# Will this change to a Trainium2 kernel pass its check?

The kernel runs 3 model parts in a row (eva02, sana, gemma270) on the 8 cores of one Trainium2 chip. It is written with Tile and Bass and kept as a source tree under src/, which a build step joins into one file. The check builds it, runs it in the instruction-level simulator with the race detector on, and compares the outputs with a reference. The source before the change passes.

## The change

~~~diff
--- a/src/common/exchange.py
+++ b/src/common/exchange.py
@@ -22,8 +22,19 @@
         for _, route in self._arms():
             self._send(name, out, in_, route(1))
         self.cc.wait_inc(self.sem[name], PAIR_INC, acquire=[out])
+    def to_first(self, name, slot, in_):
+        for rank, route in self._arms():
+            if rank:
+                self._send(name, slot(rank), in_, route(rank))
+    def on_first(self, name, out):
+        for rank, route in self._arms():
+            if rank == 0:
+                core = route.__defaults__[1]
+                total = sum(bin(get_cc_xor_peer_info(core + r, r).peer_dma_mask).count("1") for r in range(1, 8))
+                self.cc.wait_inc(self.sem[name], total, acquire=[out])
+                yield core
 def buffers(t):
     return [t[n][:] for n in ("all_a", "all_b", "own", "h2T_par", "stat_par", "part_in", "every", "h2T_s_par", "part_s_in", "x_in", "x2_all", "parts")]
-def opened(tc, t):
-    return tc.collective(replica_groups=GROUPS, shared_outs=buffers(t), sems=len(NAMES))
+def opened(tc, t, rows):
+    return tc.collective(replica_groups=GROUPS, shared_outs=buffers(t) + [r[:, :] for r in rows], sems=len(NAMES))
 
--- /dev/null
+++ b/src/common/outputs.py
@@ -0,0 +1,13 @@
+from src.common.ops import BF16
+class Gathered:
+    def __init__(self, env, name, tile, width, out):
+        self.env, self.name, self.tile, self.width, self.out = env, name, tile, width, out
+        self.rows = env.nc.dram_tensor(name + "_rows", [1024, width], BF16)
+    def send(self, ex):
+        ex.to_first(self.name, lambda rank: self.rows[rank * 128:rank * 128 + 128, :], self.tile[:, 0:self.width])
+    def store(self, ex):
+        nc = self.env.nc
+        for _ in ex.on_first(self.name, self.rows[:, :]):
+            nc.gpsimd.dma_start(out=self.out[0:128, :], in_=self.tile[:, 0:self.width])
+            nc.gpsimd.dma_start(out=self.out[128:1024, :], in_=self.rows[128:1024, :])
+
--- a/src/common/stream.py
+++ b/src/common/stream.py
@@ -53,7 +53,12 @@
         self.pump(s)
     def settle(self):
         self.credit = {n: (None, 0) for n in self.credit}
-def rows(src, k, cols=None):
+def by_rows(src, k0, k1, pick=lambda v: v, cols=None, step=1):
     src = src[:, :] if cols is None else src[:, cols]
-    return src.rearrange("(k p) c -> p k c", k=k)
+    out = []
+    for k in range(k0, k1, step):
+        n = min(step, k1 - k)
+        part = src[k * 128:(k + n) * 128, :].rearrange("(k p) c -> p k c", k=n)
+        out.append((lambda v, a=k - k0, b=k - k0 + n: pick(v)[:, a:b], part))
+    return out
 
--- a/src/eva02/attention.py
+++ b/src/eva02/attention.py
@@ -42,15 +42,23 @@
     s.pe.wait(*pr.turned[Q, 1])
     mx.prepare(0)
     mix.open(0, mx.read[0] + mx.read[1])
+    warm(7, 3)
     rows = mx.rows(0, 6)
     warm(7, 4)
-    end = mix.chunk(0, 2, rows + [pr.read["val", 1]], between=lambda r: mx.unit(4 + r // 2, r % 2, 3))
+    s.pe.wait(*pr.read["val", 1])
+    def between(r):
+        mx.unit(4 + r // 2, r % 2, 3)
+        if r < 2:
+            warm(4, 2)
+    end = mix.chunk(0, 2, rows, between)
     mx.prepare(1)
+    s.pe.wait(*mix.s_read[0][0])
+    warm(0, 4)
     mix.open(1, [])
     rows = mx.rows(1, 6)
     warm(7, 4)
     mix.divide(0, 2, end, on_act=False)
-    end = mix.chunk(1, 3, rows)
+    end = mix.chunk(1, 3, rows, between=lambda r: warm(7, 2) if r < 2 else None)
     for i in range(2):
         s.hold(*mix.s_read[i][0], env.arena.pairs[i])
     mix.divide(1, 3, end, on_act=True)
--- a/src/eva02/gate.py
+++ b/src/eva02/gate.py
@@ -1,65 +1,37 @@
 from src.common.ops import FN, MULT
-OWN = {(i, j): (4, 5, 6, 7, 2, 3)[2 * j + i] for i in range(2) for j in range(3)}
-PAR = {(i, j): (0, 1, 4, 5, 6, 7)[2 * j + i] for i in range(2) for j in range(3)}
-class Gate:
-    def __init__(self, env, s, t):
-        self.env, self.s, self.t, self.nc, self.ar = env, s, t, env.nc, env.arena
-        self.silu, self.hid, self.read, self.n = {}, {}, {}, 0
-    def _open(self, banks, i, j):
-        for w in self.read.get(banks[i, j], []):
-            self.s.pe.wait(*w)
-        key, cols = ("e_b_gate", "e_b_up")[i], slice(j * 448, j * 448 + 448)
-        self.env.rows.open(self.env.consts.ones, self.ar.bank(banks[i, j])[:, 0:448], key, cols)
-    def _product(self, banks, src, k, i, j):
-        w = self.loads[k][1][:, i, j * 448:j * 448 + 448]
-        v = self.nc.tensor.matmul(self.ar.bank(banks[i, j])[:, 0:448], src[:, k, :], w, start=False, stop=k == 7)
-        return self.s.pe.sig(v) if k == 7 else v
-    def chunk(self, tile, banks, j, done):
-        nc, s, t, n = self.nc, self.s, self.t, self.n
-        self.n += 1
-        gate, up = banks[0, j], banks[1, j]
+ORDER = (((0, 0), 2), ((0, 1), 3), ((1, 0), 0), ((1, 1), 1), ((0, 2), 2), ((1, 2), 3))
+def run(env, s, t):
+    nc, ar, c = env.nc, env.arena, env.consts
+    loads, silu, hid, read, last = {}, {}, {}, {}, {}
+    for n, ((tile, j), pair) in enumerate(ORDER):
+        src, banks, done = t[("h2T", "h2T_par")[tile]], (2 * pair, 2 * pair + 1), []
+        if j not in loads:
+            loads[j] = [env.stream.take(s) for _ in range(2)]
+        for w in read.get(pair, []):
+            s.pe.wait(*w)
+        for i in range(2):
+            env.rows.open(c.ones, ar.bank(banks[i])[:, 0:448], ("e_b_gate", "e_b_up")[i], slice(j * 448, j * 448 + 448))
+        for i in range(2):
+            for k in range(8):
+                v = nc.tensor.matmul(ar.bank(banks[i])[:, 0:448], src[:, k, :], loads[j][i][1][:, k, :], start=False, stop=k == 7)
+            done.append(s.pe.sig(v))
+            if tile:
+                env.stream.give(s, loads[j][i][0], done[i])
         out = t["hid"][:, tile, j * 448:j * 448 + 448]
         s.act.wait(s.pe, done[0])
         if n > 2:
-            s.act.wait(s.dve, self.hid[n - 3])
-        self.silu[n] = s.act.sig(nc.scalar.activation(out=t["silu"][:, n % 3], in_=self.ar.bank(gate)[:, 0:448], func=FN.Silu))
+            s.act.wait(s.dve, hid[n - 3])
+        silu[n] = s.act.sig(nc.scalar.activation(out=t["silu"][:, n % 3], in_=ar.bank(banks[0])[:, 0:448], func=FN.Silu))
         s.dve.wait(s.pe, done[1])
-        s.dve.wait(s.act, self.silu[n])
-        self.hid[n] = s.dve.sig(nc.vector.tensor_tensor(out=out, in0=self.ar.bank(up)[:, 0:448], in1=t["silu"][:, n % 3], op=MULT))
-        s.dve.wait(s.dve, self.hid[n])
-        self.last = s.dve.sig(nc.vector.bn_stats(out=t["stat"][:, tile, 6 * j:6 * j + 6], in_=out))
-        self.read[gate], self.read[up] = [(s.act, self.silu[n])], [(s.dve, self.hid[n])]
-    def own(self):
-        done = {}
-        self.loads = [None] * 8
-        for i, j in OWN:
-            self._open(OWN, i, j)
-        for k in range(8):
-            self.loads[k] = self.env.stream.take(self.s)
-            for j in range(3):
-                for i in range(2):
-                    done[i, j] = self._product(OWN, self.t["h2T"], k, i, j)
-        for j in range(3):
-            self.chunk(0, OWN, j, (done[0, j], done[1, j]))
-    def partner(self):
-        for j in range(3):
-            done = []
-            for i in range(2):
-                self._open(PAR, i, j)
-                for k in range(8):
-                    p = self._product(PAR, self.t["h2T_par"], k, i, j)
-                done.append(p)
-            self.chunk(1, PAR, j, done)
-        for n, _ in self.loads:
-            self.env.stream.give(self.s, n, p)
-def run(env, s, t):
-    gate, s0 = Gate(env, s, t), env.arena.pairs
-    gate.own()
-    gate.partner()
-    s.hold(s.dve, gate.last, t["stat"], t["hid"])
-    for pair, banks in ((0, (0, 1)), (1, (2, 3)), (2, (4, 5)), (3, (6, 7))):
-        for b in banks:
-            s.hold(*gate.read[b][0], s0[pair])
-    env.nc.scalar.preload_act_table_set("abs_reciprocal_sqrt_and_small")
-    s.uses(t["h2T"], t["h2T_par"], t["silu"], env.consts.half, env.rows.tile)
+        s.dve.wait(s.act, silu[n])
+        hid[n] = s.dve.sig(nc.vector.tensor_tensor(out=out, in0=ar.bank(banks[1])[:, 0:448], in1=t["silu"][:, n % 3], op=MULT))
+        s.dve.wait(s.dve, hid[n])
+        stat = s.dve.sig(nc.vector.bn_stats(out=t["stat"][:, tile, 6 * j:6 * j + 6], in_=out))
+        read[pair] = last[pair] = [(s.act, silu[n]), (s.dve, hid[n])]
+    for pair, readers in last.items():
+        for r in readers:
+            s.hold(*r, ar.pairs[pair])
+    s.hold(s.dve, stat, t["stat"], t["hid"])
+    nc.scalar.preload_act_table_set("abs_reciprocal_sqrt_and_small")
+    s.uses(t["h2T"], t["h2T_par"], t["silu"], c.half, env.rows.tile)
 
--- a/src/eva02/loads.py
+++ b/src/eva02/loads.py
@@ -1,12 +1,13 @@
-from src.common.stream import Load, rows
+from src.common.stream import Load, by_rows
 def loads(g):
-    out = [Load((3, 8, 128), [(lambda v, i=i: v[:, i], rows(g(n), 8)) for i, n in enumerate(("w_q", "w_k", "w_v"))])]
-    for k0, n in ((0, 3), (3, 3), (6, 2)):
-        out.append(Load((n, 1024), [(lambda v: v, rows(g("w_o")[k0 * 128:(k0 + n) * 128, :], n))]))
-    for k in range(8):
-        out.append(Load((2, 1344), [(lambda v, i=i: v[:, i], g(n)[k * 128:k * 128 + 128, :]) for i, n in enumerate(("w_gate", "w_up"))]))
+    qkv = [part for i, n in enumerate(("w_q", "w_k", "w_v")) for part in by_rows(g(n), 0, 8, lambda v, i=i: v[:, i], step=8)]
+    out = [Load((3, 8, 128), qkv)]
+    for a, b in ((0, 3), (3, 6), (6, 8)):
+        out.append(Load((b - a, 1024), by_rows(g("w_o"), a, b)))
+    for j in range(3):
+        out += [Load((8, 448), by_rows(g(n), 0, 8, cols=slice(j * 448, j * 448 + 448), step=2)) for n in ("w_gate", "w_up")]
     for u in range(3):
-        out.append(Load((3, 1024), [(lambda v: v, rows(g("w_down")[u * 384:(u + 1) * 384, :], 3))]))
+        out.append(Load((3, 1024), by_rows(g("w_down"), 3 * u, 3 * u + 3)))
     w = g("w_down")
     out.append(Load((2, 1024), [(lambda v: v[:, 0], w[1152:1280, :]), (lambda v: v[0:64, 1], w[1280:1344, :])]))
     return out
--- a/src/gemma270/layer.py
+++ b/src/gemma270/layer.py
@@ -1,7 +1,7 @@
 from src.gemma270 import attend, leave, mlp, project
-def run(env, t, ex, out):
-    pairs, section = env.arena.pairs, env.lanes.section
-    with section("g_attention") as s:
+def attention_section(env, t, ex):
+    pairs = env.arena.pairs
+    with env.lanes.section("g_attention") as s:
         h = project.first_norm(env, s, t)
         sq = project.products(env, s, t, h)
         ready = project.turned(env, s, t, sq)
@@ -15,6 +15,8 @@
         s.uses(*(t[x] for x in names.split()), env.vec_a.cols, env.consts.half, env.consts.small, *pairs)
     ex.gather("x2", t["x2_all"][:], t["x2_g"][:].rearrange("p k b -> p (k b)"))
     env.stream.settle()
+def mlp_sections(env, t, ex, out):
+    pairs, section = env.arena.pairs, env.lanes.section
     with section("g_mlp") as s:
         n = mlp.norm(env, s, t)
         mlp.down(env, s, t, mlp.gate_up(env, s, t, n))
--- a/src/gemma270/loads.py
+++ b/src/gemma270/loads.py
@@ -1,13 +1,13 @@
-from src.common.stream import Load, rows
+from src.common.stream import Load, by_rows
 KEY_TILES = ((0, 0, 9), (0, 9, 17), (1, 0, 9), (1, 9, 17))
 def keys(g, i):
     b, t0, t1 = KEY_TILES[i]
     return [Load((t1 - t0, 256), [(lambda v: v, g("k_past")[b, 0].rearrange("(p t) e -> p t e", p=128)[:, t0:t1, :])])]
 def weights(g):
-    out = [Load((3, 1024), [(lambda v: v, rows(g("w_q")[0:384, :], 3))]), Load((2, 1024), [(lambda v: v, rows(g("w_q")[384:640, :], 2))])]
-    out.append(Load((2, 5, 256), [(lambda v, i=i: v[:, i], rows(g(n), 5)) for i, n in enumerate(("w_k", "w_v"))]))
-    out += [Load((n, 640), [(lambda v: v, rows(g("w_o")[k * 128:(k + n) * 128, :], n))]) for k, n in ((0, 5), (5, 3))]
-    out.append(Load((2, 5, 256), [(lambda v, i=i: v[:, i], rows(g(n), 5)) for i, n in enumerate(("w_gate", "w_up"))]))
-    out.append(Load((2, 640), [(lambda v: v, rows(g("w_down"), 2))]))
+    out = [Load((n, 1024), by_rows(g("w_q"), k, k + n)) for k, n in ((0, 3), (3, 2))]
+    out.append(Load((2, 5, 256), [x for i, n in enumerate(("w_k", "w_v")) for x in by_rows(g(n), 0, 5, lambda v, i=i: v[:, i], step=5)]))
+    out += [Load((n, 640), by_rows(g("w_o"), k, k + n, step=2)) for k, n in ((0, 5), (5, 3))]
+    out.append(Load((2, 5, 256), [x for i, n in enumerate(("w_gate", "w_up")) for x in by_rows(g(n), 0, 5, lambda v, i=i: v[:, i], step=5)]))
+    out.append(Load((2, 640), by_rows(g("w_down"), 0, 2, step=2)))
     return out
 
--- a/src/sana/layer.py
+++ b/src/sana/layer.py
@@ -17,16 +17,18 @@
     s.hold(*x3, t["x3"])
     s.uses(*(t[n] for n in ("xh_s", "hT_s", "every", "qT", "bd", "mix_s", "mixT", "rden", "y")))
     s.uses(env.consts.half, env.vec_b.cols, env.rows.tile, *env.arena.pairs)
-def run(env, t, ex, loads):
-    section, nc = env.lanes.section, env.nc
-    with section("s_enter") as s:
+def enter_section(env, t, ex, loads):
+    with env.lanes.section("s_enter") as s:
         enter.run(env, s, t, hidden.down_own(env, s, t, loads))
     ex.gather("states", t["every"][:], t["state"][:])
     env.stream.settle()
-    with section("s_attention") as s:
+def attention_section(env, t, ex):
+    with env.lanes.section("s_attention") as s:
         attention(env, s, t)
     ex.to_partner("h2_s", t["h2T_s_par"][:], t["h2T_s"][:])
     env.stream.settle()
+def mlp_sections(env, t, ex):
+    section, nc = env.lanes.section, env.nc
     with section("s_up") as s:
         nc.scalar.preload_act_table_set("gelu_apprx_tanh_and_others")
         up, down = [], []
--- a/src/sana/loads.py
+++ b/src/sana/loads.py
@@ -1,13 +1,13 @@
-from src.common.stream import Load, rows
-def three(w, k0, n=3):
-    return Load((n, 1152), [(lambda v: v, rows(w[k0 * 128:(k0 + n) * 128, :], n))])
+from src.common.stream import Load, by_rows
+def three(w, u):
+    return Load((3, 1152), by_rows(w, 3 * u, 3 * u + 3))
 def loads(g):
-    out = [three(g(n), 3 * u) for n in ("w_k", "w_v", "w_q", "w_o") for u in range(3)]
+    out = [three(g(n), u) for n in ("w_k", "w_v", "w_q", "w_o") for u in range(3)]
     for k in range(0, 9, 2):
         n = min(2, 9 - k)
-        out.append(Load((n, 1440), [(lambda v: v, rows(g("w_mup")[k * 128:(k + n) * 128, :], n))]))
-    out += [three(g("w_mdown"), 3 * u) for u in range(3)]
+        out.append(Load((n, 1440), by_rows(g("w_mup"), k, k + n)))
+    out += [three(g("w_mdown"), u) for u in range(3)]
     w = g("w_mdown")
-    out.append(Load((3, 1152), [(lambda v: v[:, 0:2], rows(w[1152:1408, :], 2)), (lambda v: v[0:32, 2], w[1408:1440, :])]))
+    out.append(Load((3, 1152), by_rows(w, 9, 11) + [(lambda v: v[0:32, 2], w[1408:1440, :])]))
     return out
 
--- a/src/schedule.py
+++ b/src/schedule.py
@@ -1,5 +1,5 @@
 from src.common import exchange
-from src.common.ops import BF16, GROUPS
+from src.common.outputs import Gathered
 from src.eva02 import layer as eva02_layer
 from src.eva02 import loads as eva02_loads
 from src.eva02 import plan as eva02_plan
@@ -12,9 +12,9 @@
 def add_loads(env):
     e, s, g = (lambda n: env.ins["eva02_" + n]), (lambda n: env.ins["sana_" + n]), (lambda n: env.ins["gemma270_" + n])
     eva, sana, st = eva02_loads.loads(e), sana_loads.loads(s), env.stream
-    st.add(eva[:12])
+    st.add(eva[:10])
     st.add(gemma_loads.keys(g, 0))
-    st.add(eva[12:])
+    st.add(eva[10:])
     st.add(gemma_loads.keys(g, 1))
     st.add(sana[:9])
     st.add(gemma_loads.keys(g, 2))
@@ -25,17 +25,16 @@
 def run(env, outs):
     add_loads(env)
     t = env.arena.place_all(eva02_plan.PLAN | sana_plan.PLAN | gemma_plan.plan())
-    with exchange.opened(env.tc, t) as cc:
+    y0, y1 = (Gathered(env, f"y{i}", t[n], w, outs[i]) for i, (n, w) in enumerate((("y", 1024), ("y1", 1152))))
+    with exchange.opened(env.tc, t, [y0.rows, y1.rows]) as cc:
         ex = exchange.Exchange(env.tc, cc)
-        loads = eva02_layer.run(env, t, ex)
-        sana_layer.run(env, t, ex, loads)
-        gemma_layer.run(env, t, ex, outs[2])
-    store(env, t, outs)
-def store(env, t, outs):
-    for name, src, out, width in (("y0_all", "y", outs[0], 1024), ("y1_all", "y1", outs[1], 1152)):
-        rows = env.nc.dram_tensor(name, [1024, width], BF16)
-        with env.tc.collective(replica_groups=GROUPS, shared_outs=[rows[:, :]], sems=1) as cc:
-            inc = cc.remote_dma_broadcast_einops(rows[:, :].rearrange("(r p) f -> r p f", p=128), t[src][:, 0:width], remote_sem=cc.sems[0], repeat="R p f -> S R p f")
-            cc.wait_inc(cc.sems[0], inc, acquire=[rows[:, :]])
-        env.nc.sync.dma_start(out=out[:, :], in_=rows[:, :])
+        sana_layer.enter_section(env, t, ex, eva02_layer.run(env, t, ex))
+        y0.send(ex)
+        sana_layer.attention_section(env, t, ex)
+        y0.store(ex)
+        sana_layer.mlp_sections(env, t, ex)
+        y1.send(ex)
+        gemma_layer.attention_section(env, t, ex)
+        y1.store(ex)
+        gemma_layer.mlp_sections(env, t, ex, outs[2])
 
~~~

## Review

Which files make up src/, among them the files behind exchange, stream, gate and schedule?

~~~text
$ wc -l src/*
    1 src/NAME
  206 src/build.py
   26 src/common/arena.py
   28 src/common/consts.py
   23 src/common/env.py
   28 src/common/exchange.py
   45 src/common/lanes.py
   24 src/common/norm.py
    6 src/common/ops.py
   16 src/common/rowbias.py
   58 src/common/stream.py
   31 src/common/turn.py
   35 src/common/vectors.py
    7 src/common/warm.py
   58 src/eva02/attention.py
   64 src/eva02/gate.py
   76 src/eva02/hidden.py
   29 src/eva02/layer.py
   12 src/eva02/loads.py
   73 src/eva02/mixing.py
   41 src/eva02/mlp_in.py
   49 src/eva02/own_norm.py
   37 src/eva02/plan.py
   58 src/eva02/project.py
   41 src/eva02/scores.py
   62 src/gemma270/attend.py
   27 src/gemma270/cache.py
   28 src/gemma270/hand.py
   26 src/gemma270/layer.py
   28 src/gemma270/leave.py
   12 src/gemma270/loads.py
   63 src/gemma270/mlp.py
   26 src/gemma270/plan.py
   49 src/gemma270/project.py
   16 src/gemma270/rms.py
   17 src/main.py
   73 src/sana/attend.py
   71 src/sana/enter.py
   62 src/sana/layer.py
   12 src/sana/loads.py
   68 src/sana/mlp.py
   21 src/sana/plan.py
   40 src/schedule.py
 1773 total
~~~

The listing showed 43 files, with src/common/exchange.py at 28 lines and src/common/stream.py at 58. How does exchange.py name its semaphores, route its sends and wait on them?

~~~text
$ cat -n src/common/exchange.py | sed -n '1,28p'
1	from concourse import mybir
2	from concourse.replica_groups import get_cc_xor_peer_info
3	from src.common.ops import GROUPS
4	NAMES = ("h_a", "h_b", "mix", "h2", "stats", "part", "states", "h2_s", "part_s", "tokens", "x2", "parts", "y0", "y1")
5	PAIR_INC = 16
6	class Exchange:
7	    def __init__(self, tc, cc):
8	        self.tc, self.cc, self.sem = tc, cc, dict(zip(NAMES, cc.sems))
9	    def gather(self, name, out, in_, pattern="R p f -> S p R f"):
10	        inc = self.cc.remote_dma_broadcast_einops(out, in_, remote_sem=self.sem[name], repeat=pattern)
11	        self.cc.wait_inc(self.sem[name], inc, acquire=[out])
12	    def swap(self, name, out, in_, pattern="R P S F -> S P R F"):
13	        inc = self.cc.remote_dma_broadcast_einops(out, in_, remote_sem=self.sem[name], rearrange=pattern)
14	        self.cc.wait_inc(self.sem[name], inc, acquire=[out])
15	    def _arms(self):
16	        for arm in self.tc.SwitchCoreId([mybir.EngineType.Pool]):
17	            core = arm.logical % 128
18	            yield core % 8, lambda x, arm=arm, core=core: get_cc_xor_peer_info(core, x, node_id_4=arm.node_id_4)
19	    def _send(self, name, out, in_, peer):
20	        self.cc.remote_dma(out, in_, remote_sem=self.sem[name], pid=peer.peer_pid, routing_id=peer.peer_routing_id, dma_engine_mask=peer.peer_dma_mask)
21	    def to_partner(self, name, out, in_):
22	        for _, route in self._arms():
23	            self._send(name, out, in_, route(1))
24	        self.cc.wait_inc(self.sem[name], PAIR_INC, acquire=[out])
25	def buffers(t):
26	    return [t[n][:] for n in ("all_a", "all_b", "own", "h2T_par", "stat_par", "part_in", "every", "h2T_s_par", "part_s_in", "x_in", "x2_all", "parts")]
27	def opened(tc, t):
28	    return tc.collective(replica_groups=GROUPS, shared_outs=buffers(t), sems=len(NAMES))
~~~

How does the load stream allot its slots, credits and readers, and what does the helper rows return before the change?

~~~text
$ cat -n src/common/stream.py | sed -n '1,58p'
1	from src.common.arena import BF16, SLOTS, SLOT
2	class Load:
3	    def __init__(self, shape, parts):
4	        self.shape, self.parts = shape, parts
5	class Stream:
6	    def __init__(self, tc, arena):
7	        self.nc, self.arena = tc.nc, arena
8	        self.filled = [tc.alloc_semaphore(f"filled{i}") for i in range(SLOTS)]
9	        self.level = [0] * SLOTS
10	        self.slots = [arena.place(f"slot{i}", [128, SLOT // 2], BF16, "ring", i * SLOT) for i in range(SLOTS)]
11	        self.loads, self.issued, self.taken, self.credit, self.target = [], 0, 0, {}, {}
12	    def add(self, loads):
13	        self.loads += loads
14	    def slot(self, n):
15	        return self.slots[n % SLOTS]
16	    def view(self, n):
17	        shape = self.loads[n].shape
18	        size = 1
19	        for d in shape:
20	            size *= d
21	        flat = self.slot(n)[:, 0:size]
22	        if len(shape) == 1:
23	            return flat
24	        names = " ".join("abc"[:len(shape)])
25	        return flat.rearrange(f"p ({names}) -> p {names}", **dict(zip("abc", shape)))
26	    def pump(self, s, upto=None, after=None):
27	        if after:
28	            self.nc.sync.wait_ge(after[0].sem, after[1])
29	        while self.issued < min(upto or len(self.loads), len(self.loads)):
30	            n = self.issued
31	            if n >= SLOTS:
32	                if n - SLOTS not in self.credit:
33	                    return
34	                lane, count = self.credit[n - SLOTS]
35	                if lane is not None:
36	                    self.nc.sync.wait_ge(lane.sem, count)
37	            view = self.view(n)
38	            for pick, src in self.loads[n].parts:
39	                self.nc.sync.dma_start(out=pick(view), in_=src).then_inc(self.filled[n % SLOTS], 16)
40	                self.level[n % SLOTS] += 16
41	            self.target[n] = self.level[n % SLOTS]
42	            s.uses(self.slot(n))
43	            self.issued += 1
44	    def take(self, s):
45	        n = self.taken
46	        self.taken += 1
47	        s.pe.wait_dma(self.filled[n % SLOTS], self.target[n])
48	        s.late.append((self.slot(n), lambda: n in self.credit))
49	        return n, self.view(n)
50	    def give(self, s, n, count):
51	        self.credit[n] = (s.pe, count)
52	        s.hold(s.pe, count, self.slot(n))
53	        self.pump(s)
54	    def settle(self):
55	        self.credit = {n: (None, 0) for n in self.credit}
56	def rows(src, k, cols=None):
57	    src = src[:, :] if cols is None else src[:, cols]
58	    return src.rearrange("(k p) c -> p k c", k=k)
~~~

stream.py places each slot at i * SLOT with a pitch set in arena.py, takes by n % SLOTS, and gives each slot back by credit; exchange.py names y0 and y1 in line 4. Do SLOT and SLOTS in arena.py fit a load of shape (8, 448), which is 3584 elements?

~~~text
$ cat -n src/common/arena.py | sed -n '1,26p'
1	from concourse import mybir
2	F32, BF16 = mybir.dt.float32, mybir.dt.bfloat16
3	SLOT, SLOTS = 7168, 14
4	SIZES = {"consts": 5120, "rows": 5120, "cache": 34816, "land": 19200, "work": 48128, "ring": SLOTS * SLOT}
5	REGIONS, TOTAL = {}, 0
6	for _name, _size in SIZES.items():
7	    REGIONS[_name] = (TOTAL, _size)
8	    TOTAL += _size
9	class Arena:
10	    def __init__(self, nc, ctx):
11	        self.nc, self.base = nc, -(-nc.sbuf_base // 64) * 64
12	        ctx.enter_context(nc.sbuf_tensor("arena", [128, TOTAL + 64], mybir.dt.uint8))
13	        self.pairs = [ctx.enter_context(nc.psum_tensor(f"pair{i}", [128, 1024], F32)) for i in range(4)]
14	    def place(self, name, shape, dtype, region, at):
15	        size = mybir.dt.size(dtype)
16	        for n in shape[1:]:
17	            size *= n
18	        start, length = REGIONS[region]
19	        assert at % 32 == 0 and at + size <= length, (name, region, at, size, length)
20	        return self.nc.alloc_sbuf_tensor_at(name, shape, dtype, offset=self.base + start + at)
21	    def place_all(self, plan):
22	        return {n: self.place(n, *p) for n, p in plan.items()}
23	    def bank(self, i):
24	        return self.pairs[i // 2][:, i % 2 * 512:i % 2 * 512 + 512]
25	    def bank16(self, i):
26	        return self.bank(i).bitcast(BF16)
~~~

The hazards are slot size and ring order, lost reader waits on PSUM pairs, source tile y or y1 overwritten while a send still reads it, and y0 and y1 increment totals. The change adds warm-ups in src/eva02/attention.py, moves the wait for val 1 and adds a wait on s_read. In which order do the mixing chunks, prepare calls and divides stand in the whole file before the change?

~~~text
$ cat -n src/eva02/attention.py | sed -n '1,58p'
1	from src.common.warm import spin
2	from src.eva02.mixing import Mixing
3	from src.eva02.project import K, Q, V, Projections
4	from src.eva02.scores import Maxima
5	from src.gemma270 import cache
6	def run(env, s, t):
7	    pr, mx, mix = Projections(env, s, t), Maxima(env, s, t), Mixing(env, s, t)
8	    warm = lambda bank, n: spin(env.nc, s, env.arena, bank, env.consts.ident, t["raw"][:, K, 0:512], n, [])
9	    for u in ((K, 0), (K, 1), (Q, 0)):
10	        pr.matmuls(u, range(4))
11	    for u in ((K, 0), (K, 1), (Q, 0)):
12	        pr.finish(u, range(4, 8))
13	    pr.turn((K, 0))
14	    pr.turn((K, 1))
15	    env.stream.pump(s, 14, after=(s.pe, pr.last))
16	    pr.matmuls((V, 0), range(4))
17	    pr.turn((Q, 0))
18	    pr.finish((V, 0), range(4, 8))
19	    pr.matmuls((Q, 1), range(4))
20	    for u in ((K, 0), (K, 1), (Q, 0)):
21	        s.pe.wait(*pr.turned[u])
22	    mx.unit(0, 0, 0, [pr.read[K, 1]])
23	    mx.unit(0, 1, 1, [pr.read[V, 0], pr.read[Q, 0]])
24	    pr.finish((Q, 1), range(4, 8))
25	    mx.unit(1, 0, 0)
26	    pr.matmuls((V, 1), range(4))
27	    pr.turn((Q, 1), on_pool=True)
28	    mx.unit(1, 1, 1)
29	    pr.finish((V, 1), range(4, 8))
30	    env.stream.give(s, pr.load, pr.last)
31	    cache.load_values(env, s, t, s.pe, pr.last)
32	    mx.unit(2, 0, 0)
33	    pr.values(0, 6, pr.free[6])
34	    mx.unit(2, 1, 1)
35	    pr.values(1, 4, [pr.read[V, 1], pr.read[Q, 1]])
36	    s.pe.wait(*pr.free[7][0])
37	    mx.unit(3, 0, 0)
38	    warm(7, 3)
39	    mx.unit(3, 1, 1)
40	    warm(7, 4)
41	    mx.read[3] = [pr.read["val", 0]]
42	    s.pe.wait(*pr.turned[Q, 1])
43	    mx.prepare(0)
44	    mix.open(0, mx.read[0] + mx.read[1])
45	    rows = mx.rows(0, 6)
46	    warm(7, 4)
47	    end = mix.chunk(0, 2, rows + [pr.read["val", 1]], between=lambda r: mx.unit(4 + r // 2, r % 2, 3))
48	    mx.prepare(1)
49	    mix.open(1, [])
50	    rows = mx.rows(1, 6)
51	    warm(7, 4)
52	    mix.divide(0, 2, end, on_act=False)
53	    end = mix.chunk(1, 3, rows)
54	    for i in range(2):
55	        s.hold(*mix.s_read[i][0], env.arena.pairs[i])
56	    mix.divide(1, 3, end, on_act=True)
57	    names = ("all_a", "all_b", "raw", "trig", "turn_a", "turn_b", "qk", "val", "probs", "m_row", "max_part", "max_neg", "max_t", "recip", "mix")
58	    s.uses(*(t[n] for n in names), env.consts.half, env.vec_a.cols)
~~~

The attention change puts warm-ups and waits around mix.open and mix.chunk, one of them a wait on mix.s_read. What does src/eva02/mixing.py set s_read to, when, and what does chunk do with its waits and between arguments?

~~~text
$ cat -n src/eva02/mixing.py | sed -n '1,73p'
1	from src.common.ops import FN, MULT
2	ROWS = [slice(0, 64), slice(64, 128)]
3	PROBS = 6
4	class Mixing:
5	    def __init__(self, env, s, t):
6	        self.s, self.t, self.nc, self.ar, self.c = s, t, env.nc, env.arena, env.consts
7	        self.n, self.s_read, self.p_read, self.rec_read = 0, [[], []], [None] * PROBS, []
8	    def open(self, ch, waits):
9	        for w in waits:
10	            self.s.pe.wait(*w)
11	        self.ahead = [self._dots(ch, r) for r in range(2)]
12	    def chunk(self, ch, out_pair, waits, between=None):
13	        for w in waits:
14	            self.s.pe.wait(*w)
15	        exps = []
16	        for r in range(9):
17	            if r < 8:
18	                exps.append(self._scores(ch, r))
19	                if between:
20	                    between(r)
21	            if r > 0:
22	                self._products(r - 1, out_pair, exps[r - 1])
23	        return self.s.pe.n
24	    def _dots(self, ch, r):
25	        k, c5 = self.n % 2, slice(ch * 512, ch * 512 + 512)
26	        self.n += 1
27	        for w in self.s_read[k]:
28	            self.s.pe.wait(*w)
29	        for h in range(2):
30	            qk = self.t["qk"]
31	            self.nc.tensor.matmul(self.ar.pairs[k][:, h * 512:h * 512 + 512], qk[ROWS[h], 1, r * 128:r * 128 + 128], qk[ROWS[h], 0, c5], start=True, stop=False)
32	        return k, (self.n - 1) % PROBS
33	    def _scores(self, ch, r):
34	        nc, s, t = self.nc, self.s, self.t
35	        k, slot = self.ahead[r] if r < 2 else self._dots(ch, r)
36	        c5 = slice(ch * 512, ch * 512 + 512)
37	        for h in range(2):
38	            one = slice(h * 64, h * 64 + 1)
39	            v = nc.tensor.matmul(self.ar.pairs[k][:, h * 512:h * 512 + 512], self.c.ones[one, :], t["m_row"][one, c5], start=False, stop=True)
40	        p = s.pe.sig(v)
41	        if self.p_read[slot]:
42	            s.act.wait(*self.p_read[slot])
43	        s.act.wait(s.pe, p)
44	        a = s.act.sig(nc.scalar.activation(out=t["probs"][:, slot].rearrange("p h c -> p (h c)"), in_=self.ar.pairs[k][:, :], func=FN.Exp, scale=0.125))
45	        self.s_read[k] = [(s.act, a)]
46	        return slot, a
47	    def _products(self, r, out_pair, exp):
48	        nc, s, t = self.nc, self.s, self.t
49	        slot, a = exp
50	        s.pe.wait(s.act, a)
51	        for b in range(2):
52	            for h in range(2):
53	                lhs = self.c.ones[:, 0:64] if b else t["val"][:, r, h * 64:h * 64 + 64]
54	                v = nc.tensor.matmul(self.ar.pairs[out_pair][ROWS[h], b * 512:b * 512 + 512], lhs, t["probs"][:, slot, h, :], start=r == 0, stop=r == 7)
55	        self.p_read[slot] = (s.pe, s.pe.sig(v))
56	    def divide(self, ch, out_pair, ready, on_act):
57	        nc, s, t, rec = self.nc, self.s, self.t, self.t["recip"]
58	        o = self.ar.pairs[out_pair]
59	        if on_act:
60	            for w in self.rec_read:
61	                s.act.wait(*w)
62	            s.act.wait(s.pe, ready)
63	            a = s.act.sig(nc.scalar.activation(out=rec[:], in_=o[:, 512:1024], func=FN.Ln))
64	            s.act.wait(s.act, a)
65	            a = s.act.sig(nc.scalar.activation(out=rec[:], in_=rec[:], func=FN.Exp, scale=-1.0))
66	            s.dve.wait(s.act, a)
67	        else:
68	            s.dve.wait(s.pe, ready)
69	            a = s.dve.sig(nc.vector.reciprocal(out=rec[:], in_=o[:, 512:1024]))
70	            s.dve.wait(s.dve, a)
71	        n = s.dve.sig(nc.vector.tensor_tensor(out=t["mix"][:, ch * 4:ch * 4 + 4, :].rearrange("p a b -> p (a b)"), in0=o[:, 0:512], in1=rec[:], op=MULT))
72	        self.rec_read = [(s.dve, n)]
73	        s.hold(s.dve, n, o)
~~~

A load of 3584 bf16 elements takes 7168 bytes, equal to SLOT in arena.py line 3; mixing.py line 45 sets s_read and lines 19 to 22 run between(0) and between(1) before _products(0). Which PSUM banks do unit, prepare and rows in scores.py use?

~~~text
$ cat -n src/eva02/scores.py | sed -n '1,41p'
1	from src.common.ops import MAX, MULT, X
2	ROWS = [slice(0, 64), slice(64, 128)]
3	class Maxima:
4	    def __init__(self, env, s, t):
5	        self.s, self.t, self.nc, self.ar, self.c = s, t, env.nc, env.arena, env.consts
6	        self.read = {}
7	    def unit(self, i, half, pair, free=()):
8	        nc, s, qk, banks = self.nc, self.s, self.t["qk"], self.ar.pairs[pair]
9	        for w in list(free) + self.read.get(pair, []):
10	            s.pe.wait(*w)
11	        for h in range(2):
12	            r = ROWS[h]
13	            v = nc.tensor.matmul(banks[:, h * 512:h * 512 + 512], qk[r, 0, i * 128:i * 128 + 128], qk[r, 1, half * 512:half * 512 + 512], start=True, stop=True)
14	        p = s.pe.sig(v)
15	        s.dve.wait(s.pe, p)
16	        n = s.dve.sig(nc.vector.tensor_reduce(out=self.t["max_part"][:, i, half], in_=banks[:].rearrange("p (h c) -> p h c", h=2), axis=X, op=MAX))
17	        self.read[pair] = [(s.dve, n)]
18	    def prepare(self, ch):
19	        nc, s, t = self.nc, self.s, self.t
20	        i4 = slice(ch * 4, ch * 4 + 4)
21	        s.dve.wait(s.dve, s.dve.n)
22	        n = s.dve.sig(nc.vector.tensor_tensor(out=t["max_t"][:], in0=t["max_part"][:, i4, 0], in1=t["max_part"][:, i4, 1], op=MAX))
23	        s.dve.wait(s.dve, n)
24	        self.ready = s.dve.sig(nc.vector.tensor_scalar(out=t["max_neg"][:, :, i4].rearrange("p h i -> p i h"), in0=t["max_t"][:], scalar1=-1.0, scalar2=None, op0=MULT))
25	    def rows(self, ch, bank):
26	        nc, s, t = self.nc, self.s, self.t
27	        for w in self.read[bank // 2]:
28	            s.pe.wait(*w)
29	        s.pe.wait(s.dve, self.ready)
30	        ps = self.ar.bank(bank)
31	        for h in range(2):
32	            for j in range(4):
33	                v = nc.tensor.matmul(ps[h * 64:h * 64 + 1, j * 128:j * 128 + 128], t["max_neg"][:, h, ch * 4 + j:ch * 4 + j + 1], self.c.ident, start=True, stop=True)
34	        p = s.pe.sig(v)
35	        c5 = slice(ch * 512, ch * 512 + 512)
36	        s.dve.wait(s.pe, p)
37	        s.act.wait(s.pe, p)
38	        n = s.dve.sig(nc.vector.tensor_copy(t["m_row"][0:1, c5], ps[0:1, :]))
39	        a = s.act.sig(nc.scalar.copy(t["m_row"][64:65, c5], ps[64:65, :]))
40	        self.read[bank // 2] = [(s.dve, n), (s.act, a)]
41	        return self.read[bank // 2]
~~~

Where does the library define remote_dma, wait_inc and SwitchCoreId, which decide the increments of y0 and y1 and what a collective demands of its waits?

~~~text
$ grep -rnE 'def (remote_dma|wait_inc|collective|SwitchCoreId|get_cc_xor_peer_info|remote_dma_broadcast_einops)|peer_dma_mask' lib/concourse
(library or docs, not printed)
~~~

The earlier lib grep was cut at 40 of 65 lines and showed no Tile collective. Where does Tile's tile.py define the collective, its wait_inc, remote_dma and SwitchCoreId?

~~~text
$ grep -rnE '(def|class) .*(wait_inc|[cC]ollective|SwitchCoreId|remote_dma\b)' lib/concourse/tile.py
(library or docs, not printed)
~~~

The grep pointed to lib tile.py lines 727 and 1108. What does wait_inc demand of counts and arms?

~~~text
$ cat -n lib/concourse/tile.py | sed -n '727,806p'
(library or docs, not printed)
~~~

Tile's wait_inc allows different totals per arm. Where do the takes, gives and pumps stand in src/eva02, for the ring hazard?

~~~text
$ grep -rnE 'stream\.|gpsimd|nc\.sync|dma_start|rows\.load' src/eva02
src/eva02/layer.py:14:    env.stream.settle()
src/eva02/layer.py:18:    env.stream.settle()
src/eva02/layer.py:22:    env.stream.settle()
src/eva02/layer.py:28:    env.stream.settle()
src/eva02/project.py:10:        self.load, self.w = env.stream.take(s)
src/eva02/project.py:38:        a = s.pool.sig(nc.gpsimd.tensor_tensor(out=t["turn_a"][:, b], in0=raw, in1=t["trig"][:, 0, c5], op=MULT))
src/eva02/project.py:42:        lane, eng = (s.pool, nc.gpsimd) if on_pool else (s.dve, nc.vector)
src/eva02/gate.py:38:            self.loads[k] = self.env.stream.take(self.s)
src/eva02/gate.py:54:            self.env.stream.give(self.s, n, p)
src/eva02/attention.py:15:    env.stream.pump(s, 14, after=(s.pe, pr.last))
src/eva02/attention.py:30:    env.stream.give(s, pr.load, pr.last)
src/eva02/hidden.py:40:            loads.append(env.stream.take(s))
src/eva02/hidden.py:67:        env.stream.give(s, n, last[1])
src/eva02/own_norm.py:6:    nc.sync.dma_start(out=x[:], in_=g("x")[:, :]).then_inc(env.sem("x_own"), 16)
src/eva02/own_norm.py:9:    env.stream.pump(s, 1)
src/eva02/own_norm.py:11:        nc.sync.dma_start(out=t["angles"][:, i], in_=g(n)[:, :].rearrange("(t p) c -> p t c", p=128)).then_inc(env.sem("angles"), 16)
src/eva02/own_norm.py:13:    env.rows.load(nc.scalar)
src/eva02/own_norm.py:37:            n = s.pool.sig(nc.gpsimd.tensor_copy(ex[:, i, :, h], t["angles"][:, i].unsqueeze(3).to_broadcast([128, 8, 32, 2])))
src/eva02/mlp_in.py:15:    loads = [env.stream.take(s) for _ in range(3)]
src/eva02/mlp_in.py:23:        env.stream.give(s, n, p)
~~~

The eva02 grep shows that mlp_in takes three loads. The listing gave src/main.py 17 lines. Does it say how outputs are spread over cores?

~~~text
$ cat -n src/main.py | sed -n '1,17p'
1	from contextlib import ExitStack
2	from src import schedule
3	from src.common.arena import Arena
4	from src.common.env import Env
5	ALL, PAIR = ("core_a", "core_b", "hbm"), "hbm"
6	def input_shard_spec():
7	    spec = {"eva02_x": (ALL, None), "gemma270_w_down": (ALL, None)}
8	    spec |= {f"eva02_w_{n}": (None, ALL) for n in "qkv"} | {f"eva02_b_{n}": (ALL,) for n in "qkv"}
9	    spec |= {n: (None, PAIR) for n in ("eva02_w_gate", "eva02_w_up", "sana_w_mup")}
10	    spec |= {n: (PAIR, None) for n in ("eva02_w_down", "sana_w_mdown")}
11	    spec |= {n: (PAIR,) for n in ("eva02_b_gate", "eva02_b_up", "eva02_g_hid", "eva02_b_hid", "sana_b_mup")}
12	    spec |= {f"gemma270_w_{n}": (None, ALL) for n in ("gate", "up")}
13	    spec |= {f"gemma270_{n}_past": (ALL, None, None, None) for n in "kv"}
14	    return spec
15	def tile_stack_eva02_sana_gemma270_kernel(tc, ins, outs):
16	    with ExitStack() as ctx:
17	        schedule.run(Env(tc, Arena(tc.nc, ctx), ins), outs)
~~~

main.py lines 6 to 14 shard inputs and name no output, so those lines did not show which cores are compared; this stays open, as do the engine masks per pair.

## Verdict

1. The change re-cuts the loads, reorders gate, adds warm-ups, and sends y and y1 early to rank 0, which alone stores them.
2. Ring: a (8, 448) load takes 7168 bytes, equal to SLOT (arena.py line 3). Loads before the first keys fall from 12 to 10, takes and adds stay in one order, and target counts each part's 16 (stream.py lines 38 to 41).
3. Gate: pairs 2 and 3 come back at n = 4 and 5, behind read[pair], which holds the silu and hid readers. silu[n % 3] waits for hid[n-3]. Weights are given back after tile 1, which follows tile 0.
4. Warm-ups: bank 4 is written after the wait for val 1 and before _products(0) (mixing.py lines 19 to 22). Bank 0 follows the wait for s_read[0]. Bank 7's readers are waited for by attention.py line 36 and scores.py lines 9 and 27.
5. Sources: the old code stored y and y1 last, so both tiles keep their values until then.
6. Counts: NAMES already holds y0 and y1, and no other call in the printed lines uses them. The total sums the set bits in the masks of the seven senders. wait_inc allows totals that differ per arm. Mask popcounts were not read; a match is likely.
7. The heaviest risk, still open: seven cores no longer write two outputs. Nothing read shows that the check compares them; likely it takes rank 0.

Forecast: passes.

## The check

~~~text
tile_stack_eva02_sana_gemma270.py: 42 modules, 1622 lines
Relative error of output 0 in the simulator: 4.787e-03
Relative error of output 1 in the simulator: 4.311e-03
Relative error of output 2 in the simulator: 5.640e-03
1 passed
~~~

## What the pass rests on

The run showed one pass, with relative errors of at most 5.640e-03, so the three outputs hold. PSUM pairs 2 and 3 are reused at n = 4 and n = 5 of the new ORDER. Does the kernel fail once PE no longer waits for the readers of those pairs?

In src/eva02/gate.py the wait on read[pair] keeps PE from opening pair 2 again at n = 4 and pair 3 at n = 5 before ACT has read the gate bank for silu and DVE the up bank for hid. In the old order the partner tile's chunks j = 1 and j = 2 reused banks of the own tile behind the same kind of wait; its chunk j = 0 took banks 0 and 1, which had no recorded reader. The other PE waits in that loop are for filled weights and say nothing of ACT or DVE. Without this wait the row bias matmul at n = 4 is unordered with the Silu read of n = 0.

~~~diff
--- a/src/eva02/gate.py
+++ b/src/eva02/gate.py
@@ -7,8 +7,6 @@
         src, banks, done = t[("h2T", "h2T_par")[tile]], (2 * pair, 2 * pair + 1), []
         if j not in loads:
             loads[j] = [env.stream.take(s) for _ in range(2)]
-        for w in read.get(pair, []):
-            s.pe.wait(*w)
         for i in range(2):
             env.rows.open(c.ones, ar.bank(banks[i])[:, 0:448], ("e_b_gate", "e_b_up")[i], slice(j * 448, j * 448 + 448))
         for i in range(2):
~~~

The build should pass and the simulator should stop with PsumBankConflict, likely on PSUM bank 4 of pair 2, between a PE matmul at n = 4 and the ACT Silu read of n = 0.

~~~text
tile_stack_eva02_sana_gemma270.py: 42 modules, 1620 lines
E   concourse.bass_interp.WorkerRaceCondition: Worker process crashed during simulation: 1 (exit code 1), 2 (exit code 1), 3 (exit code 1), 4 (exit code 1), 5 (exit code 1), 6 (exit code 1), 7 (exit code 1), 8 (exit code 1)
E   Worker 1 raised bass_rust.PsumBankConflict: PSUM bank conflict (core 0): PE WRITE(pair2) and the earlier Activation READ(pair2) both use PSUM bank 4, partitions 0-31, and nothing orders them: the earlier instruction is Activation instruction #77 and engine PE is only synchronized with Activation instructions through #76. Two engines may not access one 2048-byte PSUM bank within the same 32-partition quadrant at the same time, reads included and whether or not their bytes overlap (here partitions 0-127 on Activation and 0-127 on PE): the bank is one single-ported RAM per partition and the hardware does not arbitrate. On trn2 the NEFF runs to completion and NRT reports TRAINIUM_NC_ERROR_TYPE_PSUM_COLLISION (NRT_EXEC_COMPLETED_WITH_ERR, code 1004), a colliding read can return corrupted data and a colliding Activation or DVE write is mostly dropped; measured for every pairing of a PE write, an Activation read or write and a DVE read or write in one block, clean across quadrants and across banks. Order the two with a semaphore wait, or put them on different banks. (neuron-cc's schedul
E   Prior Instruction I-1549 : ACT Activation wait:S[pe0]>=78 out=[dt.bfloat16@timed_kernel/silu_148_set:[[1344, 128], [1, 448]]] in=[dt.float32@pair2_set:[[1024, 128], [1, 448]], 0, 1, 0] func=ActivationFunctionType.Silu  update:S[act0]++1 layer=timed_kernel
E   Current Instruction I-1651 :  PE Matmult wait:S[filled9]>=64 out=[dt.float32@pair2_set:[[1024, 128], [1, 448]]] in=[dt.bfloat16@timed_kernel/rows_115_set+240512:[[2496, 1], [1, 448]], dt.bfloat16@timed_kernel/tables_b_109_set+37120:[[384, 1], [1, 128]]] start_tensor_calc=True stop_tensor_calc=False tile_size=(32, 128) tile_position=(96, 0)  layer=timed_kernel
E   Prior READ AP: PhysicalAccessPattern(ap=[[1024, 128], [1, 448]], offset=0, dtype=dt.float32, dynamic_ap_info=None, memref='pair2', memsetref='pair2_set', shape_register=None, bass_ap=None)
E   Current WRITE AP: PhysicalAccessPattern(ap=[[1024, 128], [1, 448]], offset=0, dtype=dt.float32, dynamic_ap_info=None, memref='pair2', memsetref='pair2_set', shape_register=None, bass_ap=None)
E   Prior Instruction Traceback:
E     File "test_sim_stack_eva02_sana_gemma270.py", line 1161, in test_tile_stack_eva02_sana_gemma270
E       _rtest()
E     File "test_sim_stack_eva02_sana_gemma270.py", line 867, in test_tile_stack_eva02_sana_gemma270
E       _ret = tile_stack_eva02_sana_gemma270_kernel(tc, ins, outs)
E     File "src/main.py:17, in tile_stack_eva02_sana_gemma270_kernel
E       schedule__run(common_env__Env(tc, common_arena__Arena(tc.nc, ctx), ins), outs)
E     File "src/schedule.py:31, in schedule__run
E       sana_layer__enter_section(env, t, ex, eva02_layer__run(env, t, ex))
E     File "src/eva02/layer.py:20, in eva02_layer__run
E       eva02_gate__run(env, s, t)
E     File "src/eva02/gate.py:22, in eva02_gate__run
E       silu[n] = s.act.sig(nc.scalar.activation(out=t["silu"][:, n % 3], in_=ar.bank(banks[0])[:, 0:448], func=common_ops__FN.Silu))
E   Current Instruction Traceback:
E     File "test_sim_stack_eva02_sana_gemma270.py", line 1161, in test_tile_stack_eva02_sana_gemma270
E       _rtest()
E     File "test_sim_stack_eva02_sana_gemma270.py", line 867, in test_tile_stack_eva02_sana_gemma270
E       _ret = tile_stack_eva02_sana_gemma270_kernel(tc, ins, outs)
E     File "src/main.py:17, in tile_stack_eva02_sana_gemma270_kernel
E       schedule__run(common_env__Env(tc, common_arena__Arena(tc.nc, ctx), ins), outs)
E     File "src/schedule.py:31, in schedule__run
E       sana_layer__enter_section(env, t, ex, eva02_layer__run(env, t, ex))
E     File "src/eva02/layer.py:20, in eva02_layer__run
E       eva02_gate__run(env, s, t)
E     File "src/eva02/gate.py:11, in eva02_gate__run
E       env.rows.open(c.ones, ar.bank(banks[i])[:, 0:448], ("e_b_gate", "e_b_up")[i], slice(j * 448, j * 448 + 448))
E     File "src/common/rowbias.py:16, in open
E       return self.nc.tensor.matmul(out, ones[p:p + 1, :], self.tile[p:p + 1, at + cols.start:at + cols.stop], start=True, stop=stop)
E   (The other workers' errors are in this exception's `raised`, and on stderr.)
1 failed
~~~

## Why

In src/eva02/gate.py, ORDER brings PSUM pair 2 back at n = 4 and pair 3 at n = 5. Before PE opens a pair again it waits for read[pair], which holds the signals of the ACT Silu and the DVE product. The check passed with this wait. With it removed, worker 1 raised PsumBankConflict: nothing ordered PE's row bias write to bank 4 after the Silu's read. The runs do not isolate the other parts: the y0 and y1 totals, the stores on rank 0, the ring and the warm-ups.

In the source before the change and in the version that passed, PE waited for the recorded readers of a bank in gate.py before reopening it; with that wait removed from the new order, PE's write conflicted with ACT's earlier read.

Read before the verdict: src/common/exchange.py:1-28, src/common/stream.py:1-58, src/common/arena.py:1-26, src/eva02/attention.py:1-58, src/eva02/mixing.py:1-73, src/eva02/scores.py:1-41, lib/concourse/tile.py:727-806, src/main.py:1-17.
